# Will this change to a Trainium2 kernel pass its check?

The kernel runs 3 model parts in a row (aimv2, helium, llama1b) on the 8 cores of one Trainium2 chip. It is written with Tile and Bass and kept as a source tree under src/, which a build step joins into one file. The check builds it, runs it in the instruction-level simulator with the race detector on, and compares the outputs with a reference. The source before the change passes.

## The change

~~~diff
--- a/src/aimv2/stages.py
+++ b/src/aimv2/stages.py
@@ -24,6 +24,11 @@
 def output(K):
     with K.section("helium_twice") as (nc, A, L, W, R):
         angles.twice(nc, A, L, W)
+        raw = K.X.handle.sems[0].sem
+        print("RAW", type(raw), raw)
+        for k in range(2, 17, 2):
+            nc.sync.wait_ge(getattr(raw, "sem", raw), k)
+            nc.sync.nop(cycle_cnt=8)
     K.warm(8)
     with K.section("aimv2_output") as (nc, A, L, W, R):
         n = projection.residual(nc, A, L, W, R)
~~~

## Review

The diff adds waits of nc.sync on a semaphore taken from K.X.handle.sems[0].sem, for values 2 to 16 in steps of 2, inside output(K) of src/aimv2/stages.py. What stands around this hunk, and which other calls there use K.X?

~~~text
$ cat -n src/aimv2/stages.py | sed -n '1,60p'
1	from src.aimv2 import close as closing
2	from src.aimv2 import config, front, loads
3	from src.aimv2 import mlp as hidden
4	from src.aimv2 import output as projection
5	from src.common import norms, pe
6	from src.helium import angles, fold
7	from src.helium import loads as h_loads
8	from src.llama1b import cache
9	from src.llama1b import loads as l_loads
10	def attention(K):
11	    with K.section("aimv2_attention") as (nc, A, L, W, R):
12	        nc.scalar.preload_act_table_set(norms.TABLES)
13	        loads.first(nc, A, W, K.ins, K.table)
14	        norms.constants(nc, A, L)
15	        loads.output(nc, A, W, K.ins, (0, 1))
16	        K.pid = nc.sync.partition_id()
17	        loads.second(nc, A, W, K.ins, K.pid)
18	        loads.output(nc, A, W, K.ins, (2, 3))
19	        loads.third(nc, A, W, K.ins, K.table)
20	        h_loads.small(nc, A, W, K.ins)
21	        l_loads.small(nc, A, W, K.ins)
22	        front.run(nc, A, L, W, R)
23	    K.X.move(K.A["a_mixS"][:, :, :], K.A["a_mixT"][:, :], rearrange="R e (S t) -> S e R t", sizes=dict(R=8, S=8, t=64))
24	def output(K):
25	    with K.section("helium_twice") as (nc, A, L, W, R):
26	        angles.twice(nc, A, L, W)
27	    K.warm(8)
28	    with K.section("aimv2_output") as (nc, A, L, W, R):
29	        n = projection.residual(nc, A, L, W, R)
30	        for g in range(2):
31	            s = projection.project(nc, A, L, R, g, n)
32	            if g == 0:
33	                L.pe.hold(nc.sync, A.ready["a_mixS", 0][1])
34	                for name in ("q", "k"):
35	                    h_loads.raw(nc, A, W, K.ins, name)
36	        pe.warm(nc, A, L, 2)
37	        n = projection.factor(nc, A, L, R, A["a_sq"], A["a_rs"][:, :], s, 1024, config.EPS)
38	        for h in range(2):
39	            projection.spread(nc, A, L, h, n)
40	        nc.scalar.preload_act_table_set("silu_and_others")
41	        L.ends(A, pe="a_wo a_mixS a_sq ones consts", act="a_xrT a_x1 a_sq a_rs eps", dve="a_xrT a_x1 a_xg a_g a_rs")
42	    for h in range(2):
43	        K.X.move(K.A[f"a_hmT{h}"][:, :, :, :], K.A[f"a_hm{h}"][:, :, :], repeat="R p k t -> S p R k t")
44	    with K.section("helium_fold_q") as (nc, A, L, W, R):
45	        fold.gains(nc, A, L, W)
46	        fold.chunks(nc, A, L, W, "q", range(8))
47	        L.ends(A, dve="h_g2 h_g")
48	        angles.turn(nc, A, L, R)
49	        pe.warm(nc, A, L, 16)
50	def send(K, h, p):
51	    K.X.move(K.A[f"a_rp{h}{p}"][:, :, :, :], K.A[f"a_yp{h}{p}"][:, :, :, :].rearrange("p s k t -> p (s k t)"),
52	             rearrange="R p (S k t) -> S p R k t", sizes=dict(R=8, S=8, k=4, t=32))
53	def down(K, h, p):
54	    with K.section(f"aimv2_down{h}{p}") as (nc, A, L, W, R):
55	        hidden.down(nc, A, L, R, h, p, 0)
56	        if h == 0:
57	            fold.chunks(nc, A, L, W, "k", range(4 * p, 4 * p + 4))
58	        else:
59	            cache.pairs(nc, A, L, W, "K", p)
60	        L.ends(A, pe=f"a_wd a_hid{h}")
~~~

Line 23 of stages.py moves a_mixT into a_mixS through K.X.move at the end of attention(K), and lines 42-43 and 51 move again later. Line 23 did not show what K.X is. Where in src are K.X, handle, sems and the semaphore allocation set?

~~~text
$ grep -rnE 'K\.X\b|self\.X\b|\.X =|handle|sems\b|\.sem\b|wait_ge|semaphore' src
src/aimv2/stages.py:23:    K.X.move(K.A["a_mixS"][:, :, :], K.A["a_mixT"][:, :], rearrange="R e (S t) -> S e R t", sizes=dict(R=8, S=8, t=64))
src/aimv2/stages.py:43:        K.X.move(K.A[f"a_hmT{h}"][:, :, :, :], K.A[f"a_hm{h}"][:, :, :], repeat="R p k t -> S p R k t")
src/aimv2/stages.py:51:    K.X.move(K.A[f"a_rp{h}{p}"][:, :, :, :], K.A[f"a_yp{h}{p}"][:, :, :, :].rearrange("p s k t -> p (s k t)"),
src/aimv2/stages.py:86:    K.X.move(K.A["a_uT0"][:, :, :, :], K.A["a_u0"][:, :, :], repeat="R p k t -> S p R k t")
src/aimv2/stages.py:96:    K.X.move(K.A["a_uT1"][:, :, :, :], K.A["a_u1"][:, :, :], repeat="R p k t -> S p R k t")
src/aimv2/stages.py:102:        K.X.move(K.A["h_x20"][:, 0, :], K.A["a_rows0"][16:32, :, :].rearrange("t c n -> t (c n)"), rearrange="R t (S n) -> S (R t) n",
src/aimv2/stages.py:105:        K.X.move(K.A["h_x21"][:, :, :], K.A["a_rows1"][:, :, :].rearrange("t c n -> t (c n)"),
src/aimv2/stages.py:109:    K.X.to_first(y0[:, 2 * h:2 * h + 2, :], lambda r: [(y0[16 * r:16 * r + 16, 2 * h + i, :], rows[16 * i:16 * i + 16, 0, :]) for i in range(2)])
src/common/kit.py:14:        self.X, self.pid = None, None
src/common/kit.py:19:        with self.tc.manual_schedule(engines=ordered), exchange.opened(self.tc, [self.A[n][:] for n in RECEIVED], 24) as self.X:
src/common/lanes.py:4:        self.home, self.sem, self.n, self.seen = home, home.tc.alloc_semaphore(name), 0, {}
src/common/lanes.py:6:        ins.then_inc(self.sem, by)
src/common/lanes.py:11:            engine.wait_ge(self.sem, n)
src/common/lanes.py:14:        self.home.done.setdefault((self.sem, self.n), []).extend(t[:] for t in tensors)
src/common/lanes.py:33:                    self.done.setdefault((lane.sem, lane.n), [])
src/common/exchange.py:7:    def __init__(self, tc, handle):
src/common/exchange.py:8:        self.tc, self.handle, self.used = tc, handle, 0
src/common/exchange.py:11:        return self.handle.sems[self.used - 1]
src/common/exchange.py:14:        inc = self.handle.remote_dma_broadcast_einops(out, src, remote_sem=sem, **pattern)
src/common/exchange.py:15:        self.handle.wait_inc(sem, inc, acquire=[out])
src/common/exchange.py:22:                self.handle.remote_dma(dst, src, remote_sem=sem, pid=to.peer_pid, routing_id=to.peer_routing_id,
src/common/exchange.py:25:                self.handle.wait_inc(sem, total, acquire=[out])
src/common/exchange.py:30:    with tc.collective(replica_groups=GROUPS, shared_outs=outs, sems=count) as handle:
src/common/exchange.py:31:        yield Exchange(tc, handle)
src/llama1b/stages.py:46:    K.X.to_first(K.A["l_rp"][:, :], lambda r: [(K.A["l_rp"][16 * r:16 * r + 16, :], K.A["l_yp"][:, :])])
src/helium/stages.py:24:        K.X.move(K.A["h_scoutA"][:, :, :, :], K.A["h_scout"][:, :, :], repeat="R p h t -> S p R h t")
src/helium/stages.py:28:    K.X.move(K.A[f"h_mixA{i}"][:, :, :, :], K.A[f"h_mix{i}"][:, :, :], repeat="R p h t -> S p R h t")
src/helium/stages.py:34:    K.X.move(K.A["h_x3A"][:, :, :, :], K.A["h_x3"][:, :, :], repeat="R p n t -> S p R n t")
src/helium/stages.py:39:    K.X.to_first(y1[:, :, :], lambda r: [(y1[:, r, :], K.A[f"h_y1{i}"][:, :])])
~~~

K.X is the Exchange that kit.py line 19 opens with 24 semaphores; sems[used-1] at exchange.py line 11 takes each in turn. The names around those lines are partly hidden by the grep. How does Exchange pick the semaphore, and does wait_inc at line 15 already wait on the same one?

~~~text
$ cat -n src/common/exchange.py | sed -n '1,35p'
1	from contextlib import contextmanager
2	from concourse.mybir import EngineType as E
3	from concourse.replica_groups import get_cc_xor_peer_info
4	GROUPS = [list(range(8))]
5	NODE = 128
6	class Exchange:
7	    def __init__(self, tc, handle):
8	        self.tc, self.handle, self.used = tc, handle, 0
9	    def slot(self):
10	        self.used += 1
11	        return self.handle.sems[self.used - 1]
12	    def move(self, out, src, **pattern):
13	        sem = self.slot()
14	        inc = self.handle.remote_dma_broadcast_einops(out, src, remote_sem=sem, **pattern)
15	        self.handle.wait_inc(sem, inc, acquire=[out])
16	    def to_first(self, out, pairs):
17	        sem, total = self.slot(), sum(bin(peer(r, r).peer_dma_mask).count("1") * len(pairs(r)) for r in range(8))
18	        for arm in self.tc.SwitchCoreId([E.Pool], n=NODE):
19	            rank = arm.logical % 8
20	            to = peer(arm.logical, rank)
21	            for dst, src in pairs(rank):
22	                self.handle.remote_dma(dst, src, remote_sem=sem, pid=to.peer_pid, routing_id=to.peer_routing_id,
23	                                       dma_engine_mask=to.peer_dma_mask)
24	            if rank == 0:
25	                self.handle.wait_inc(sem, total, acquire=[out])
26	def peer(core, distance):
27	    return get_cc_xor_peer_info(core, distance)
28	@contextmanager
29	def opened(tc, outs, count):
30	    with tc.collective(replica_groups=GROUPS, shared_outs=outs, sems=count) as handle:
31	        yield Exchange(tc, handle)
~~~

Lines 9-15 give the first move the first semaphore, sems[0], broadcast increments it, and wait_inc gets the returned count inc with acquire=[out]. These lines did not show which engine waits, nor the size of inc. Where in the library are wait_inc and remote_dma_broadcast_einops defined?

~~~text
$ grep -rnE 'wait_inc|def remote_dma_broadcast_einops|shared_outs|semaphore race|SemaphoreRace|semaphore_race|sem_race' lib/concourse
(library or docs, not printed)
~~~

The search pointed to race_detector.pyi line 42, where SemaphoreRace is a class of its own, and bass.py 811; the square_exchange.py text says of that kernel that its wait_inc executes nothing and that its waits come from Tile. It did not show the TileCollectiveContext code. Which pages in docs state when a semaphore wait counts as a race?

~~~text
$ grep -rnE 'SemaphoreRace|[Ss]emaphore race|different increments|remote_sem\b|wait_inc|partial(ly)? (wait|count)|\.sems\b|unordered inc' docs
(library or docs, not printed)
~~~

Line 120 of docs 02-tile lists earlier wait_inc calls for a collective's semaphores under a default wait at the entry of critical sections, whose conditions were not shown; lines 328-329 speak of where a wait_inc is traced. They did not show what counts as a semaphore race. How does kit.py, which held K.X in the earlier grep, open a section, and does it turn that entry wait off?

~~~text
$ cat -n src/common/kit.py | sed -n '1,60p'
1	from contextlib import contextmanager
2	from concourse.mybir import EngineType as E
3	from src.common import arena, consts, exchange, lanes, pe, ring, stream
4	RECEIVED = ("a_mixS", "a_hmT0", "a_hmT1", "a_rp00", "a_rp01", "a_rp10", "a_rp11", "a_uT0", "a_uT1", "a_y0A", "h_x20", "h_x21", "h_scoutA", "h_x3A",
5	            "h_mixA0", "h_mixA1", "h_mixA2", "h_y1A0", "h_y1A1", "h_y1A2", "l_rp")
6	class Kit:
7	    def __init__(self, tc, ins, tables):
8	        self.tc, self.nc, self.ins = tc, tc.nc, ins
9	        self.A = arena.Arena(self.nc)
10	        self.A.plan(*tables)
11	        self.table = self.nc.inline_tensor(consts.table(), "consts")
12	        self.L = lanes.Lanes(tc, 12)
13	        self.W, self.R = stream.Stream(self.nc, self.A, self.L), ring.Ring(self.A, range(7))
14	        self.X, self.pid = None, None
15	    @contextmanager
16	    def exchanges(self):
17	        ordered = {E.PE, E.Activation, E.DVE, E.Pool}
18	        self.nc.gpsimd.memset(self.A["l_rp"][:, :], 0.0)
19	        with self.tc.manual_schedule(engines=ordered), exchange.opened(self.tc, [self.A[n][:] for n in RECEIVED], 24) as self.X:
20	            yield
21	    def warm(self, count):
22	        with self.section("warm") as (nc, A, L, W, R):
23	            pe.warm(nc, A, L, count)
24	    @contextmanager
25	    def section(self, name):
26	        with self.L.section(name):
27	            self.W.open()
28	            self.R.open()
29	            self.A.ready.clear()
30	            yield self.nc, self.A, self.L, self.W, self.R
~~~

Kit.section opens Lanes.section, so kit.py lines 25-30 did not show the entry waits; line 17 leaves the sync engine out of the ordered set. Does lanes.py make each section a critical one, so that the sync engine waits or not for the exchange before its entry?

~~~text
$ cat -n src/common/lanes.py | sed -n '1,75p'
1	from contextlib import contextmanager
2	class Lane:
3	    def __init__(self, home, name):
4	        self.home, self.sem, self.n, self.seen = home, home.tc.alloc_semaphore(name), 0, {}
5	    def up(self, ins, by=1):
6	        ins.then_inc(self.sem, by)
7	        self.n += by
8	        return self.n
9	    def hold(self, engine, n):
10	        if n > self.seen.get(engine.engine, 0):
11	            engine.wait_ge(self.sem, n)
12	            self.seen[engine.engine] = n
13	    def last(self, *tensors):
14	        self.home.done.setdefault((self.sem, self.n), []).extend(t[:] for t in tensors)
15	class Lanes:
16	    def __init__(self, tc, loads):
17	        self.tc, self.done = tc, None
18	        self.pe, self.act, self.dve, self.pool = (Lane(self, n) for n in ("pe", "act", "dve", "pool"))
19	        self.loads = [Lane(self, f"load{i}") for i in range(loads)]
20	    def ends(self, A, **names):
21	        for lane, text in names.items():
22	            getattr(self, lane).last(*(A[name] for name in text.split()))
23	    @contextmanager
24	    def section(self, name):
25	        lanes = [self.pe, self.act, self.dve, self.pool, *self.loads]
26	        for lane in lanes:
27	            lane.n, lane.seen = 0, {}
28	        self.done = {}
29	        with self.tc.tile_critical(name=name, done=self.done):
30	            yield
31	            for lane in lanes:
32	                if lane.n:
33	                    self.done.setdefault((lane.sem, lane.n), [])
34	        self.done = None
~~~

Lanes.section opens tc.tile_critical(name, done) at line 29; whether the default of docs 02-tile line 120 holds for such a section is open. lanes.py did not show its exact extent. Hazards named: waits that several senders' increments meet, a count 16 above the real total, a missing .sem, and sync work beside done. What does 02-tile say of waits and of done in such a section?

~~~text
$ grep -rnE 'tile_critical|at the entry|critical section|done=|entry wait|wait_inc' docs/trainium-docs/programming-models/02-tile.md
(library or docs, not printed)
~~~

Line 118 of 02-tile limits that entry wait to sections without a done argument, and lanes.py line 29 passes done, so the default wait likely falls away. Line 324 warns that a wait on the kernel's own semaphore, inside a critical section or with its count held in a register, may be put ahead of the increment in the schedule. The list did not show what a done section still waits for; which waits remain for the sync engine, and for which tensors?

~~~text
$ cat -n docs/trainium-docs/programming-models/02-tile.md | sed -n '116,166p'
(library or docs, not printed)
~~~

Lines 149-157 of 02-tile: in a section with done, Tile adds waits for the tensors an instruction accesses, and the added wait and nop name none; no wait for the exchange's semaphore was listed. The race rule is still open. The earlier search pointed to race_detector.pyi line 42: when does the detector raise SemaphoreRace for a wait?

~~~text
$ cat -n lib/concourse/race_detector.pyi | sed -n '1,75p'
(library or docs, not printed)
~~~

The stub at race_detector.pyi line 42 names SemaphoreRace without its rule, so the lines did not show when it is raised. The risk is a wait at 2 to 14 on arrivals from several senders. Which lines of docs state how the simulator judges a wait that can be met before all increments arrived?

~~~text
$ grep -rnE '(intermediate|partial|ambiguous|smaller|lower) (value|count|sem)|[Rr]ace detector.*(semaphore|wait)|(semaphore|wait_ge|increment).*(race detector|\braces?\b)|increments? (of|from) (different|several|two|both)|which increment' docs/trainium-docs
(library or docs, not printed)
~~~

Line 152 of 05-dma-engines says of a DMA's completion semaphore that an intermediate count does not tell which bytes landed, and that with two DMAs in flight on one semaphore a wait can pass early; the detector's rule stays open. The remaining count hazard is whether 16 is reachable. The library search pointed to bass.py line 811: what increments does remote_dma_broadcast_einops describe there?

~~~text
$ cat -n lib/concourse/bass.py | sed -n '800,870p'
(library or docs, not printed)
~~~

Lines 811-846 of bass.py hand the arguments, plain APs first made into MultiPartitionAPs, to the Rust side, so they did not show the increment total, and whether 16 is reachable stays open, as does the type of sems[0].sem. The waits at 2 to 14 on arrivals from several senders weigh most. Does the check report a semaphore race for them?

## Verdict

1. The change adds eight sync-engine waits, at 2 to 16 in steps of 2 with a nop after each, on sems[0].sem in helium_twice.
2. exchange.py 9-15 gives each move the next semaphore. stages.py 23 is likely the first move, so sems[0] counts the arrivals of a_mixS. Line 15 declares one wait_inc for the whole returned inc, with acquire=[out]; Tile orders readers of a_mixS by that count.
3. lanes.py 29 opens the section with done, so the default entry wait for the wait_incs scheduled earlier (02-tile 120) does not apply; by lines 149-153 waits follow accessed tensors. The added waits and nops name none. Nothing read makes the sync engine wait for the full count first.
4. Semaphore race: the pattern at stages.py 23 has R=8 and S=8, so arrivals come likely from several cores, unordered with each other. A wait at 2 can then be met by different increments. 05-dma-engines 152 says of a DMA's completion semaphore that an intermediate count does not tell which bytes landed. No line read closes this; it weighs most. The detector's rule was not readable in the stub (race_detector.pyi 42), so it is likely, not shown.
5. Deadlock: if inc is below 16, the last wait never passes; bass.py 811-846 did not show inc. Open. 02-tile 324 also warns of a wait placed before its increment; kit.py 17 leaves sync out of the ordered engines. Open, weighed lower.
6. Refused: whether sems[0] has .sem was not read. Open, weighed lower.
7. Memory: the added lines touch no tile.

Forecast: semaphore race.

## The check

~~~text
tile_stack_aimv2_helium_llama1b.py: 43 modules, 1383 lines
E   concourse.bass_interp.WorkerRaceCondition: Worker process crashed during simulation: 2 (exit code 1), 4 (exit code 1)
E   Worker 2 raised bass_rust.SemaphoreRace: core 3 (I-681) increments semaphore 117:collective_0_88 from 2 to 4 and is ordered neither after SP (I-692)'s wait for it >= 2 nor after core 1 (I-681) (incremented it to 2), which that wait counted: on hardware it may land first and be what that wait saw instead.
E   (The other workers' errors are in this exception's `raised`, and on stderr.)
1 failed
~~~

## Finding the cause

The result confirmed a semaphore race: worker 2, core 1, reports core 3's increment from 2 to 4 of collective_0_88 against SP's wait at 2, which core 1's own increment met. The total stays open. What further counts do the other workers report in check.log?

~~~text
$ grep -rnE 'RAW|SemaphoreRace|increments semaphore|collective_0_88' check.log
32:bass_rust.SemaphoreRace: core 3 (I-681) increments semaphore 117:collective_0_88 from 2 to 4 and is ordered neither after SP (I-692)'s wait for it >= 2 nor after core 1 (I-681) (incremented it to 2), which that wait counted: on hardware it may land first and be what that wait saw instead.
48:bass_rust.SemaphoreRace: core 1 (I-681) increments semaphore 117:collective_0_88 from 2 to 4 and is ordered neither after SP (I-692)'s wait for it >= 2 nor after core 3 (I-681) (incremented it to 2), which that wait counted: on hardware it may land first and be what that wait saw instead.
63:E   Worker 2 raised bass_rust.SemaphoreRace: core 3 (I-681) increments semaphore 117:collective_0_88 from 2 to 4 and is ordered neither after SP (I-692)'s wait for it >= 2 nor after core 1 (I-681) (incremented it to 2), which that wait counted: on hardware it may land first and be what that wait saw instead.
~~~

Line 14 of exchange.py gets the total as the return value inc, and bass.py 811-846 did not show its size. A cure by one wait needs that size and a way to state it. Which lines of lib/concourse/tile.py define wait_inc and remote_dma_broadcast_einops, and what do they say of the count they return?

~~~text
$ grep -rnE 'def wait_inc|def remote_dma_broadcast_einops|remote_sem_inc|block_collective|CollectiveSemaphore\b|class CollectiveSem' lib/concourse/tile.py
(library or docs, not printed)
~~~

check.log lines 32 and 48 name semaphore 117, collective_0_88, and show arrivals of 2 from cores 1 and 3; tile.py line 1009 returns the trigger's remote_sem_inc. The total is not printed. What does wait_inc at tile.py line 727 say of its count and of waits by other engines?

~~~text
$ cat -n lib/concourse/tile.py | sed -n '727,806p'
(library or docs, not printed)
~~~

The search result placed remote_dma_broadcast_einops at tile.py line 952, with the return at line 1009, but its text was not shown, and the total for one receiver is open. What do lines 952-1009 say of the increment that each receiver sees?

~~~text
$ cat -n lib/concourse/tile.py | sed -n '952,1012p'
(library or docs, not printed)
~~~

Lines 967-1009 of tile.py say that the call returns the amount to wait for, and lines 737-746 that by default a wait_inc marker executes nothing, save on a kept semaphore (line 754); neither gave the figure. check.log shows only steps of 2. Which lines in the library state what remote_sem_inc counts?

~~~text
$ grep -rnE 'remote_sem_inc|sem_inc_per|increments? .*remote_sem|remote_sem.* increment' lib/concourse
(library or docs, not printed)
~~~

The earlier lines showed increments to 2 and from 2 to 4 on semaphore 117 and did not show what resets it later. A cured wait must not meet such a clear unordered. Which lines of tile.py say when a collective's semaphore is rebased or cleared?

~~~text
$ grep -rnE 'REBASE|rebase|sem_clear|starts? (at|from) (0|zero)' lib/concourse/tile.py
(library or docs, not printed)
~~~

The library search listed mybir.pyi lines 1175 and 1192 without a figure, so the total is taken from what move gets at exchange.py line 14. The second search gave descriptor-ring REBASE lines in tile.py and showed no clear of semaphore 117. Does one wait at the whole amount remove the race?

Worker 2, which is core 1, and check.log line 48 name semaphore 117, collective_0_88, the raw form of K.X.handle.sems[0]. The a_mixS exchange at stages.py line 23 likely took that slot, since Exchange.slot hands out slots from the first. Core 1 and core 3 each add 2 to it, at I-681, and nothing orders the two sends. The loop added in helium_twice makes the SP engine wait at 2 (I-692): in the run core 1's 2 met it, but core 3's 2 could have landed first. Any step below the full amount can likely be met by a different subset of senders; range(2, 17, 2) begins with such a step. The amount returned to move at exchange.py line 14 is the value that requires every arrival.

~~~diff
--- a/src/aimv2/stages.py
+++ b/src/aimv2/stages.py
@@ -20,14 +20,14 @@
         h_loads.small(nc, A, W, K.ins)
         l_loads.small(nc, A, W, K.ins)
         front.run(nc, A, L, W, R)
-    K.X.move(K.A["a_mixS"][:, :, :], K.A["a_mixT"][:, :], rearrange="R e (S t) -> S e R t", sizes=dict(R=8, S=8, t=64))
+    K.arrived = K.X.move(K.A["a_mixS"][:, :, :], K.A["a_mixT"][:, :], rearrange="R e (S t) -> S e R t", sizes=dict(R=8, S=8, t=64))
 def output(K):
     with K.section("helium_twice") as (nc, A, L, W, R):
         angles.twice(nc, A, L, W)
         raw = K.X.handle.sems[0].sem
         print("RAW", type(raw), raw)
-        for k in range(2, 17, 2):
-            nc.sync.wait_ge(getattr(raw, "sem", raw), k)
+        nc.sync.wait_ge(getattr(raw, "sem", raw), K.arrived)
+        for _ in range(8):
             nc.sync.nop(cycle_cnt=8)
     K.warm(8)
     with K.section("aimv2_output") as (nc, A, L, W, R):
--- a/src/common/exchange.py
+++ b/src/common/exchange.py
@@ -13,6 +13,7 @@
         sem = self.slot()
         inc = self.handle.remote_dma_broadcast_einops(out, src, remote_sem=sem, **pattern)
         self.handle.wait_inc(sem, inc, acquire=[out])
+        return inc
     def to_first(self, out, pairs):
         sem, total = self.slot(), sum(bin(peer(r, r).peer_dma_mask).count("1") * len(pairs(r)) for r in range(8))
         for arm in self.tc.SwitchCoreId([E.Pool], n=NODE):
~~~

The check likely passes: SP waits once, for the full amount that the a_mixS exchange announces, so no increment can replace another in that wait, and the eight nops stay behind it. A remaining risk is a later reset of the semaphore that nothing orders with SP's wait.

~~~text
tile_stack_aimv2_helium_llama1b.py: 43 modules, 1384 lines
Relative error of output 0 in the simulator: 3.955e-03
Relative error of output 1 in the simulator: 6.541e-03
Relative error of output 2 in the simulator: 7.869e-03
1 passed
~~~

The fix was run again with one part left out at a time (lines of the changed kernel):
- src/aimv2/stages.py:23: needed; without it: E   AttributeError: 'common_kit__Kit' object has no attribute 'arrived'
- src/aimv2/stages.py:29: needed; without it: E   concourse.bass_interp.WorkerRaceCondition: Worker process crashed during simulation: 1 (exit code 1), 2 (exit code 1), 5 (exit code 1), 6 (exit code 1), 7 (exit code 1), 8 (exit code 1)
- src/common/exchange.py:16: needed; without it: E   TypeError: expected ScalarInput (int | RuntimeValue | RegisterHandle | Register64Pair | RegisterHandles), got NoneType

## Why

In src/aimv2/stages.py, the loop added to helium_twice made SP wait in steps, at 2 first, on the semaphore of K.X.handle.sems[0]. Worker 2 (core 1) raised SemaphoreRace on semaphore 117, collective_0_88: the wait at 2 counted core 1's increment, while core 3's increment from 2 to 4 was ordered neither after that wait nor after core 1's increment, so it might have landed first. With one wait at the amount that move in exchange.py returns, the check passed; with the replacement at line 29 left out, it ended in WorkerRaceCondition again. The printed reports name the wait at 2 alone, so the runs do not isolate whether the later steps race too. In these runs a wait at 2 on unordered arrivals failed, whereas waiting for the exchange's whole returned amount held.

Read before the verdict: src/aimv2/stages.py:1-60, src/common/exchange.py:1-35, src/common/kit.py:1-60, src/common/lanes.py:1-75, docs/trainium-docs/programming-models/02-tile.md:116-166, lib/concourse/race_detector.pyi:1-75, lib/concourse/bass.py:800-870.
